# Will this change to a Trainium2 kernel pass its check?

The kernel runs 3 model parts in a row (w2v, aftf, olmo1) on the 8 cores of one Trainium2 chip. It is written with Tile and Bass and kept as a source tree under src/, which a build step joins into one file. The check builds it, runs it in the instruction-level simulator with the race detector on, and compares the outputs with a reference. The source before the change passes.

## The change

~~~diff
--- a/src/aftf/plan.py
+++ b/src/aftf/plan.py
@@ -61,6 +61,5 @@
         m.send(land)
         rest()
         y = env.hold.tile([P, KT, OWN], BF16, "y1")
-        m.add_up(land, self.own.z, y)
-        return y
+        return y, m.add_up(land, self.own.z, y)
 
--- a/src/olmo1/config.py
+++ b/src/olmo1/config.py
@@ -8,6 +8,7 @@
 SENDERS = TOKENS // OWN
 EPS = 1e-6
 OUT = 256
+ASIDE = 24 * 1024
 BLOCK = 512
 KT_HALF = 4
 VECTORS = ["olmo1_g_m"]
--- a/src/olmo1/loads.py
+++ b/src/olmo1/loads.py
@@ -1,5 +1,7 @@
-from src.common.stream import row_tiles
-from src.olmo1.config import BLOCK, HID, HID_TILES, KT_HALF
+from src.common.arena import SLOT_BYTES
+from src.common.base import BF16, P
+from src.common.stream import SLOT, fetch, row_tiles
+from src.olmo1.config import ASIDE, BLOCK, HID, HID_TILES, KT_HALF
 def loads(ins):
     gate, up, down = (row_tiles(ins[f"olmo1_w_{n}"]) for n in ("gate", "up", "down"))
     out = []
@@ -9,9 +11,17 @@
             for q in range(2):
                 first = q * KT_HALF
                 out.append([w[:, at : at + KT_HALF, c] for at in (first, 2 * KT_HALF + first)])
-    return out + [down[:, 2 * i : 2 * i + 2, :] for i in range(HID_TILES // 2)]
+    return out + [down[:, 2 * i : 2 * i + 2, :] for i in range(HID_TILES // 2 - 1)]
+class Aside:
+    def __init__(self, env, behind):
+        self.slot = env.arena.space("mlp", skip=ASIDE, size=SLOT_BYTES).tile([P, SLOT], BF16, "olmo_aside")
+        self.view = self.slot[:].rearrange("p (k n) -> p k n", k=2)
+        src = row_tiles(env.ins["olmo1_w_down"])[:, HID_TILES - 2 : HID_TILES, :]
+        fetch(env, env.tc.alloc_semaphore("olmo_aside"), self.slot, [(self.view, src)], behind=behind)
 class Weights:
     def __init__(self, blocks):
         n = 4 * HID // BLOCK
         self.glu, self.down = blocks[:n], blocks[n:]
+    def load_last(self, env, behind):
+        self.down.append(Aside(env, behind))
 
--- a/src/olmo1/plan.py
+++ b/src/olmo1/plan.py
@@ -1,7 +1,7 @@
 from src.common.base import BF16, D, P
 from src.common.rows import to_rows
 from src.olmo1 import entry, finish, glu
-from src.olmo1.config import HID_TILES, OWN, ROW_TILES, WIDTH
+from src.olmo1.config import ASIDE, HID_TILES, OWN, ROW_TILES, WIDTH
 from src.olmo1.fold import Fold
 from src.olmo1.loads import Weights, loads
 class Olmo1:
@@ -11,7 +11,7 @@
         self.fold = Fold(self.env, self.env.hold, self.weights.glu)
         return self.fold
     def enter(self, y1, land):
-        self.space = self.env.arena.space("mlp")
+        self.space = self.env.arena.space("mlp", size=ASIDE)
         entry.norm_gather(self.env, self.space, y1, land)
         self.rows = to_rows(self.env, self.space, 4, y1[:], OWN, "y1", copies=2)
     def hidden(self, land):
--- a/src/schedule.py
+++ b/src/schedule.py
@@ -45,7 +45,8 @@
         with session(env, SecondLands(env, y0), 13) as lands:
             aftf.second_norm(lands.h2)
             w2v.fill(9)
-            y1 = aftf.mlp(lands.share, fold, lambda: w2v.finish(lands.rest_share))
+            y1, summed = aftf.mlp(lands.share, fold, lambda: w2v.finish(lands.rest_share))
+            olmo1.weights.load_last(env, summed)
             olmo1.enter(y1, lands.unit)
             w2v.add_rest(lands.rest_share)
             first = olmo1.hidden(lands.unit)
~~~

## Review

The diff moves the last olmo1 down block from the weight stream to a slot in the space named mlp, with skip ASIDE, behind a value that add_up returns. Where in src are the spaces of the arena, the function fetch, SLOT_BYTES, add_up and load-related names defined and used?

~~~text
$ grep -rnE 'arena\.space|def space|def fetch|fetch\(|SLOT_BYTES|def add_up|add_up\(|\.mlp\(|weights\.down|alloc_semaphore' src
src/olmo1/plan.py:14:        self.space = self.env.arena.space("mlp")
src/olmo1/plan.py:30:        self.down = glu.Down(self.env, self.weights.down, self.hid)
src/schedule.py:18:    env.hold = env.arena.space("hold")
src/schedule.py:22:    env.stream = Stream(env, env.arena.space("ring").turns(SLOTS, [P, SLOT], BF16, "slot"))
src/schedule.py:30:            side = env.arena.space("lands", skip=SIDE)
src/schedule.py:35:            w2v.mlp(lands, aftf.prepare)
src/schedule.py:48:            y1 = aftf.mlp(lands.share, fold, lambda: w2v.finish(lands.rest_share))
src/common/section.py:4:        self.sem, self.value = env.tc.alloc_semaphore(f"{engine}_count"), 0
src/common/arena.py:4:SLOT_BYTES = 8 * KIB
src/common/arena.py:6:ZONES = dict(hold=12 * KIB, lands=38 * KIB, work=36 * KIB, mlp=4 * SLOT_BYTES, ring=SLOTS * SLOT_BYTES)
src/common/arena.py:23:        return n * SLOT_BYTES
src/common/arena.py:24:    def space(self, zone, skip=0, size=None):
src/common/stream.py:15:def fetch(env, sem, tile, transfers, queue=None, behind=None):
src/common/stream.py:23:        self.sems = [env.tc.alloc_semaphore(f"slot{i}") for i in range(SLOTS)]
src/common/stream.py:40:            fetch(self.env, self.sems[self.loaded % SLOTS], slot, list(zip(block.views, block.srcs)), behind=self.gate)
src/common/lands.py:7:        space = env.arena.space("lands")
src/common/lands.py:19:        nc, space = env.nc, env.arena.space("lands", skip=LONG)
src/common/columns.py:17:        fetch(env, env.tc.alloc_semaphore(f"cols_{group}"), stage, transfers, queue)
src/aftf/near.py:12:        fetch(env, env.tc.alloc_semaphore("pos"), self.pos, [(self.pos[:], src)], env.nc.sync)
src/aftf/mlp.py:9:        work = env.arena.space("work", skip=W2V_BYTES)
src/aftf/mlp.py:31:        env, nc, weights = self.env, self.env.nc, self.weights.down
src/aftf/mlp.py:53:    def add_up(self, lands, z, y):
src/aftf/plan.py:64:        m.add_up(land, self.own.z, y)
src/w2v/output.py:10:def add_up(env, ps, z, y, cols):
src/w2v/plan.py:25:        env, w_o, self.space = self.env, self.weights.w_o, self.env.arena.space("work")
src/w2v/plan.py:73:        output.add_up(env, total[:].rearrange("p (m t) -> p m t", m=KT), self.z, self.y, NEXT)
src/w2v/plan.py:78:        space = env.arena.space("work", skip=self.hids.at - env.arena.base["work"], size=1024)
src/w2v/plan.py:101:            output.add_up(env, total[:].rearrange("p (m t) -> p m t", m=KT), self.z, self.y, cols)
src/w2v/plan.py:102:        self.rest_rows = output.turn_rest(env, env.arena.space("work", skip=REST_AT, size=REST_END - REST_AT), self.y)
src/w2v/plan.py:106:        self.next_rows = output.turn_next(self.env, self.env.arena.space("work", skip=NEXT_BYTES_AT), self.y)
src/w2v/loads.py:11:        space = env.arena.space("mlp")
src/w2v/loads.py:13:        self.sems = [env.tc.alloc_semaphore(f"w2v_mlp{i}") for i in range(2 * n)]
src/w2v/loads.py:21:                fetch(env, self.sems[2 * j + side], tile, [(dst, src)], behind=behind)
src/w2v/attend.py:35:    work, ring = env.arena.space("work"), env.arena.space("ring", skip=env.arena.base_of_slot(2))
src/w2v/attend.py:41:    sems = [*env.stream.lend(9), env.tc.alloc_semaphore("entry"), *weights.sems]
src/w2v/qkv.py:38:            fetch(env, sems(), tile, [(tile[:], env.ins[name][:].rearrange(order, p=P))], env.nc.scalar)
src/w2v/qkv.py:40:        fetch(env, sems(), self.rows, biases, env.nc.scalar)
src/w2v/qkv.py:42:        fetch(self.env, sem, self.raw[j], [(self.raw[j][:], row_runs(self.env.ins[f"w2v_w_{'qkv'[j]}"]))])
src/w2v/entry.py:21:        fetch(self.env, sem, tile, [(tile[:], x[:, at : at + count, :])])
~~~

The grep showed zone mlp as 4 slots of 8 KIB in src/common/arena.py, shared by src/w2v/loads.py line 11 and src/olmo1/plan.py line 14, and fetch in src/common/stream.py line 15. What does fetch do with queue and behind, and how are blocks and slots counted in Stream?

~~~text
$ cat -n src/common/stream.py | sed -n '1,75p'
1	from src.common.arena import SLOTS
2	from src.common.base import P
3	from src.common.order import wait_for
4	SLOT = 4096
5	class Block:
6	    def __init__(self, stream, srcs):
7	        self.stream, self.srcs, self.views, self.slot, self.over = stream, srcs, None, None, False
8	        assert all(s.shape[0] == P for s in srcs) and sum(s.shape[1] * s.shape[2] for s in srcs) <= SLOT
9	    @property
10	    def view(self):
11	        (one,) = self.views
12	        return one
13	    def done(self):
14	        self.stream.release(self)
15	def fetch(env, sem, tile, transfers, queue=None, behind=None):
16	    with env.tc.tile_critical(name="fetch", done={(sem, 16 * len(transfers)): [tile]}):
17	        wait_for(env, env.tc.active_crit_inst, behind)
18	        for dst, src in transfers:
19	            (queue or env.nc.sync).dma_start(dst, src).then_inc(sem, 16)
20	class Stream:
21	    def __init__(self, env, slots):
22	        self.env, self.slots, self.blocks, self.loaded, self.freed = env, slots, [], 0, 0
23	        self.sems = [env.tc.alloc_semaphore(f"slot{i}") for i in range(SLOTS)]
24	        self.gate, self.paused = None, True
25	    def lend(self, count):
26	        return self.sems[:-count-1:-1]
27	    def plan(self, loads):
28	        new = [Block(self, src if isinstance(src, list) else [src]) for src in loads]
29	        self.blocks += new
30	        return new
31	    def fill(self, upto):
32	        while self.loaded < min(upto, len(self.blocks)):
33	            block = self.blocks[self.loaded]
34	            slot, at, block.views = self.slots(), 0, []
35	            block.slot = slot
36	            for src in block.srcs:
37	                _, k, n = src.shape
38	                block.views.append(slot[:, at : at + k * n].rearrange("p (k n) -> p k n", k=k))
39	                at += k * n
40	            fetch(self.env, self.sems[self.loaded % SLOTS], slot, list(zip(block.views, block.srcs)), behind=self.gate)
41	            self.loaded += 1
42	    def release(self, block):
43	        block.over = True
44	        while self.freed < len(self.blocks) and self.blocks[self.freed].over:
45	            self.freed += 1
46	        if not self.paused:
47	            self.fill(self.freed + SLOTS)
48	    def pause(self):
49	        self.paused = True
50	    def more(self, count, gate):
51	        self.gate = gate
52	        assert self.loaded + count <= self.freed + SLOTS
53	        self.fill(self.loaded + count)
54	    def resume(self, gate):
55	        self.paused, self.gate = False, gate
56	        self.fill(self.freed + SLOTS)
57	def row_tiles(w):
58	    return w[:, :].rearrange("(k p) n -> p k n", p=P)
59	def row_runs(w):
60	    return w[:, :].rearrange("(p k) n -> p k n", p=P)
~~~

The grep pointed to src/w2v/loads.py line 11 as another user of zone mlp, with the semaphores w2v_mlp at line 13 and a fetch with behind at line 21. Which tiles lie in mlp there, and at which offsets?

~~~text
$ cat -n src/w2v/loads.py | sed -n '1,50p'
1	from src.common.base import BF16, KT, P
2	from src.common.mlp import BLOCK, TILES
3	from src.common.stream import SLOT, fetch, row_tiles
4	from src.w2v.config import HID
5	def loads(ins):
6	    w_o = row_tiles(ins["w2v_w_o"])
7	    return [w_o[:, 0:4, :], w_o[:, 4:8, :]]
8	class Weights:
9	    def __init__(self, env, blocks):
10	        self.env, self.w_o, n = env, blocks, HID // BLOCK
11	        space = env.arena.space("mlp")
12	        self.mlp = [[space.tile([P, SLOT], BF16, f"w2v_{side}{j}") for side in ("up", "down")] for j in range(n)]
13	        self.sems = [env.tc.alloc_semaphore(f"w2v_mlp{i}") for i in range(2 * n)]
14	    def load_mlp(self, behind):
15	        env, ins = self.env, self.env.ins
16	        up, down = row_tiles(ins["w2v_w_up"]), row_tiles(ins["w2v_w_down"])
17	        for j, tiles in enumerate(self.mlp):
18	            srcs = up[:, :, j * BLOCK : (j + 1) * BLOCK], down[:, j * TILES : (j + 1) * TILES, :]
19	            for side, (tile, src) in enumerate(zip(tiles, srcs)):
20	                dst = tile[:].rearrange("p (k n) -> p k n", k=(KT, TILES)[side])
21	                fetch(env, self.sems[2 * j + side], tile, [(dst, src)], behind=behind)
~~~

The grep pointed to src/aftf/mlp.py line 53 as the add_up whose result the diff now hands on as the behind of the new fetch. What does add_up return, on which engine, and what does the aftf MLP read and write before it?

~~~text
$ cat -n src/aftf/mlp.py | sed -n '1,65p'
1	from src.common.base import ACT, ALU, BF16, CORES, F32, KT, P
2	from src.common.norm import bias_through
3	from src.common.section import free, section, wait
4	from src.aftf.config import HID_TILES, OWN, TOKENS, W2V_BYTES
5	class SharedMlp:
6	    def __init__(self, env, space, weights, h, b_up):
7	        self.env, self.weights, self.h, self.b_up = env, weights, h, b_up
8	        self.hid = space.tile([P, HID_TILES, TOKENS], BF16, "aftf_hid")
9	        work = env.arena.space("work", skip=W2V_BYTES)
10	        self.parts = [work.tile([P, CORES, KT // 2, OWN], BF16, f"aftf_part{i}") for i in range(2)]
11	        self.ups = [env.arena.bank(i, [P, TOKENS], F32, f"aftf_up_ps{i}") for i in range(HID_TILES)]
12	    def biases(self):
13	        env, up = self.env, self.weights.up.view
14	        shift = env.hold.tile([P, KT], BF16, "aftf_shift_m")
15	        env.nc.vector.tensor_copy(shift[:], env.cols["aftf_b_m"])
16	        self.bias = env.hold.tile([P, HID_TILES], F32, "aftf_up_bias")
17	        bias_through(env, 4, lambda i, k: up[:, k, i * P : (i + 1) * P], shift, self.b_up, self.bias[:], "aftf_up_bias")
18	    def up(self):
19	        nc, up, first = self.env.nc, self.weights.up.view, None
20	        for half in range(2):
21	            for i, ps in enumerate(self.ups):
22	                for k in range(half * KT // 2, (half + 1) * KT // 2):
23	                    act = self.h[half][:, :, k % (KT // 2), :]
24	                    mm = nc.tensor.matmul(ps[:], up[:, k, i * P : (i + 1) * P], act, start=k == 0, stop=k == KT - 1, skip_group_check=True)
25	                    first = first or mm
26	                if half:
27	                    nc.scalar.activation(self.hid[:, i, :], ps[:], ACT.Gelu_apprx_tanh, bias=self.bias[:, i : i + 1])
28	        self.weights.up.done()
29	        return first
30	    def down(self):
31	        env, nc, weights = self.env, self.env.nc, self.weights.down
32	        pe, act = env.counters["pe"], env.counters["act"]
33	        banks = [env.arena.bank(b, [P, TOKENS], F32, f"aftf_down_ps{b}") for b in range(HID_TILES)]
34	        emptied = {}
35	        with section(env, "aftf_down", pe, act) as done:
36	            for m in range(KT):
37	                ps, (half, at) = banks[m % len(banks)], divmod(m, KT // 2)
38	                wait(nc.tensor, act, emptied.get(m - len(banks)))
39	                for i in range(HID_TILES):
40	                    w = weights.view[:, i, m * P : (m + 1) * P]
41	                    last = nc.tensor.matmul(ps[:], w, self.hid[:, i, :], start=i == 0, stop=i == HID_TILES - 1)
42	                wait(nc.scalar, pe, pe.up(last))
43	                copy = nc.scalar.copy(self.parts[half][:, :, at, :], ps[:].rearrange("p (s t) -> p s t", t=OWN))
44	                emptied[m] = act.up(copy)
45	                if at == KT // 2 - 1:
46	                    free(done, act, [self.parts[half]])
47	            free(done, pe, [self.hid, weights.slot, *banks])
48	            free(done, act, banks)
49	        weights.done()
50	    def send(self, lands):
51	        flat = "p s m t -> p s (m t)"
52	        self.env.links.scatter([(land[:], part[:].rearrange(flat)) for land, part in zip(lands, self.parts)], "R p S a -> S p R a")
53	    def add_up(self, lands, z, y):
54	        nc, ps, first = self.env.nc, self.env.arena.bank(4, [P, 2, KT // 2 * OWN], F32, "aftf_sum_ps"), None
55	        for half, land in enumerate(lands):
56	            for r in range(CORES):
57	                mm = nc.tensor.matmul(ps[:, half], self.env.consts.identity[:], land[:, r, :], start=r == 0, stop=r == CORES - 1)
58	                first = first or mm
59	        nc.vector.tensor_tensor(y[:].rearrange("p m t -> p (m t)"), ps[:].rearrange("p h c -> p (h c)"), z[:].rearrange("p m t -> p (m t)"), ALU.add)
60	        return first
~~~

The reads answered: fetch issues on sync when no queue is given, after a wait for behind; w2v up and down tiles lie in mlp; add_up returns its first matmul on tensor. Among the hazards are overlap with w2v_down tiles, a lost wait, and queue or ring order. The earlier grep pointed to src/w2v/plan.py lines 78 to 106. Where are the w2v weights read and freed relative to the finish callback?

~~~text
$ cat -n src/w2v/plan.py | sed -n '34,108p'
34	        ahead = own.Part(env, w_o, lands.mix, res, self.z, NEXT, (0,), 3, scratch, None, "w2v_next")
35	        behind = own.Part(env, w_o, lands.mix, res, self.z, REST, (1, 2), 1, scratch, self.side.over(), "w2v_rest")
36	        warm(env, 5, 3.0)
37	        ahead.project()
38	        ahead.add()
39	        behind.project(range(0, KT // 2))
40	        ahead.norm.mean()
41	        behind.project(range(KT // 2, KT))
42	        for block in w_o:
43	            block.done()
44	        ahead.norm.variance()
45	        ahead.finish(self.h_next[:])
46	        env.links.quad_gather(lands.next[:], self.h_next[:].rearrange("p k t -> p (k t)"))
47	        behind.add()
48	        warm(env, 4, 2.0)
49	        behind.norm.mean()
50	        env.stream.more(3, behind.norm.spread())
51	        behind.norm.gained()
52	        behind.norm.root(then=tables.GELU)
53	        normed = behind.finish(self.h_rest[:])
54	        env.links.quad_gather(lands.rest[:], self.h_rest[:].rearrange("p k t -> p (k t)"))
55	        own.add_bias(env, self.z, normed)
56	        self.thirds, self.land = list(range(THIRDS)), lands.rest
57	    def _pass(self, land, cols, acc, banks, space, name):
58	        act, b_up = land[:].rearrange("p q (k t) -> p q k t", k=KT), (self.env.cols.tiles["w2v"], self.env.cols["w2v_b_up"])
59	        n = QUAD * (cols.stop - cols.start)
60	        return Pass(self.env, self.weights.mlp, land, lambda k: act[:, :, k, cols], n, b_up, acc, banks, space, name)
61	    def mlp(self, lands, beside):
62	        env, nc = self.env, self.env.nc
63	        acc = Accumulators(env, (4, 5, 6, 7), QUAD * ODD, "w2v_acc")
64	        self._pass(lands.next, slice(0, ODD), acc, (0, 3), self.scratch, "w2v_next_mlp").run()
65	        parts = self.scratch.tile([P, QUAD, KT, ODD], BF16, "w2v_next_parts")
66	        def keep(ps, m):
67	            copy = nc.vector.tensor_copy if m.start // acc.per % 2 else nc.scalar.copy
68	            copy(parts[:, :, m, :].rearrange("p q m t -> p m q t"), ps.rearrange("p m (q t) -> p m q t", q=QUAD))
69	        acc.drain(keep)
70	        env.links.quad_scatter(lands.next_share[:], parts[:].rearrange("p q m t -> p q (m t)"))
71	        beside()
72	        total = output.total(env, lands.next_share, 0, slice(0, KT * ODD))
73	        output.add_up(env, total[:].rearrange("p (m t) -> p m t", m=KT), self.z, self.y, NEXT)
74	        self._next_third()
75	    def _next_third(self):
76	        env, i = self.env, self.thirds[0]
77	        self.acc = Accumulators(env, (6, 7), QUAD * THIRD, f"w2v_acc{i}")
78	        space = env.arena.space("work", skip=self.hids.at - env.arena.base["work"], size=1024)
79	        self.rest = self._pass(self.land, slice(i * THIRD, (i + 1) * THIRD), self.acc, (0, 5), space, f"w2v_rest_mlp{i}")
80	    def fill(self, count):
81	        while count > 0 and self.thirds:
82	            count -= self.rest.step(count)
83	            if not self.rest.left():
84	                self._keep_third(self.thirds.pop(0))
85	                if self.thirds:
86	                    self._next_third()
87	    def _keep_third(self, i):
88	        nc, parts = self.env.nc, self.rest_parts
89	        def keep(ps, m):
90	            copy = nc.vector.tensor_copy if m.start else nc.scalar.copy
91	            copy(parts[:, :, i, m, :].rearrange("p q m t -> p m q t"), ps.rearrange("p m (q t) -> p m q t", q=QUAD))
92	        self.acc.drain(keep)
93	    def finish(self, land):
94	        self.fill(1000)
95	        self.env.links.quad_scatter(land[:], self.rest_parts[:].rearrange("p q i m t -> p q (i m t)"))
96	    def add_rest(self, land):
97	        env, n = self.env, KT * THIRD
98	        for i in range(THIRDS):
99	            total = output.total(env, land, 5 + i, slice(i * n, (i + 1) * n))
100	            cols = slice(REST.start + i * THIRD, REST.start + (i + 1) * THIRD)
101	            output.add_up(env, total[:].rearrange("p (m t) -> p m t", m=KT), self.z, self.y, cols)
102	        self.rest_rows = output.turn_rest(env, env.arena.space("work", skip=REST_AT, size=REST_END - REST_AT), self.y)
103	    def next_tokens(self):
104	        return self.y[:, :, NEXT]
105	    def turn_next(self):
106	        self.next_rows = output.turn_next(self.env, self.env.arena.space("work", skip=NEXT_BYTES_AT), self.y)
107	    def send_next(self, land, behind):
108	        return output.send_next(self.env, self.next_rows, land, behind)
~~~

src/w2v/plan.py lines 60 and 79 to 95 showed that finish runs the steps still left of the rest passes, which read self.weights.mlp, and then scatters; no explicit free of those tiles stands there. The first hunk of the diff points to src/aftf/plan.py. Where does the finish callback stand in the program order relative to the matmuls of add_up?

~~~text
$ cat -n src/aftf/plan.py | sed -n '28,66p'
28	        norm.variance(load, then=tables.GELU)
29	        own.gather_norm(env, norm, h, land)
30	        self.features = Features(env, space.over(), self.weights, self.bias, land, self.near.turned)
31	    def keys(self):
32	        self.features.keys()
33	        self.env.stream.more(3, self.features.first)
34	        return self.features.first
35	    def mix(self, land, fill):
36	        f = self.features
37	        f.values()
38	        f.turn_keys()
39	        fill(1)
40	        f.denominator()
41	        f.gates()
42	        f.turn_values()
43	        fill(1)
44	        f.mix(self.mixed[:])
45	        self.env.links.scatter([(land[:], self.mixed[:])], "R p (S a) -> S p R a")
46	    def project(self, land):
47	        self.own = own.Own(self.env, self.space.over(), self.x, self.weights.w_o, land)
48	        self.env.stream.more(2, self.own.project())
49	    def second_norm(self, land):
50	        self.own.second_norm()
51	        self.env.links.gather_halves(land, self.own.h)
52	        self.shared = SharedMlp(self.env, self.own.space.over(), self.weights, land, self.env.cols["aftf_b_mup"])
53	    def mlp(self, land, fold, rest):
54	        env, m = self.env, self.shared
55	        m.biases()
56	        fold.step(3)
57	        env.stream.more(3, m.up())
58	        fold.step(3)
59	        m.down()
60	        fold.step(1)
61	        m.send(land)
62	        rest()
63	        y = env.hold.tile([P, KT, OWN], BF16, "y1")
64	        m.add_up(land, self.own.z, y)
65	        return y
~~~

src/aftf/plan.py lines 62 to 64 showed rest() standing before add_up, so the program order puts the w2v rest steps ahead of the returned matmul. src/olmo1/plan.py line 30 hands weights.down to glu.Down. Which attributes of its blocks, such as view, slot and done, does Down use, and which does Aside in the diff lack?

~~~text
$ cat -n src/olmo1/glu.py | sed -n '30,92p'
30	                self._mult(i)
31	        return start
32	    def rest(self, tiles):
33	        env, nc = self.env, self.env.nc
34	        pe, act, dve = (env.counters[n] for n in ("pe", "act", "dve"))
35	        silu_at, mult_at = {}, {}
36	        with section(env, "glu", pe, act, dve) as done:
37	            for i in tiles:
38	                wait(nc.tensor, act, silu_at.get(i - 2))
39	                gate = pe.up(self._products(i, 0)[-1])
40	                wait(nc.tensor, dve, mult_at.get(i - 2))
41	                up = pe.up(self._products(i, 1)[-1])
42	                wait(nc.scalar, dve, mult_at.get(i - 2))
43	                wait(nc.scalar, pe, gate)
44	                silu_at[i] = act.up(self._silu(i))
45	                wait(nc.vector, act, silu_at[i])
46	                wait(nc.vector, pe, up)
47	                mult_at[i] = dve.up(self._mult(i))
48	                if i % TILES == TILES - 1:
49	                    free(done, pe, [b.slot for b in self.blocks[i - TILES + 1 : i + 1]])
50	            free(done, pe, [*self.unit, *self.sides[0], *self.sides[1]])
51	            free(done, act, [*self.sides[0], *self.silus])
52	            free(done, dve, [*self.sides[1], *self.silus, self.hid])
53	        for block in self.blocks[: tiles.stop // TILES * TILES]:
54	            block.done()
55	        return self.hid
56	class Down:
57	    def __init__(self, env, blocks, hid):
58	        self.env, self.blocks, self.hid = env, blocks, hid
59	    def _products(self, t, c, ps):
60	        rows, cols = slice(t * P, (t + 1) * P), slice(c * BANK, (c + 1) * BANK)
61	        def product(i):
62	            w = self.blocks[i // 2].view[:, i % 2, cols]
63	            return self.env.nc.tensor.matmul(ps[:], self.hid[:, i, rows], w, start=i == 0, stop=i == HID_TILES - 1)
64	        return [product(i) for i in range(HID_TILES)]
65	    def _banks(self, t):
66	        return [self.env.arena.bank(4 * (1 - t) + c, [P, BANK], F32, "down_ps") for c in range(WIDTH // BANK)]
67	    def first(self, part):
68	        nc, starts = self.env.nc, []
69	        for c, ps in enumerate(self._banks(0)):
70	            starts.append(self._products(0, c, ps)[-1])
71	            copy = nc.vector.tensor_copy if c % 2 else nc.scalar.copy
72	            copy(part[:, c * BANK : (c + 1) * BANK], ps[:])
73	        return starts[0]
74	    def second(self, part):
75	        env, nc, banks = self.env, self.env.nc, self._banks(1)
76	        pe, act, dve = (env.counters[n] for n in ("pe", "act", "dve"))
77	        with section(env, "down", pe, act, dve) as done:
78	            for c, ps in enumerate(banks):
79	                engine, copy, counter = (nc.vector, nc.vector.tensor_copy, dve) if c % 2 else (nc.scalar, nc.scalar.copy, act)
80	                wait(engine, pe, pe.up(self._products(1, c, ps)[-1]))
81	                counter.up(copy(part[:, c * BANK : (c + 1) * BANK], ps[:]))
82	            free(done, pe, [self.hid, *banks, *(b.slot for b in self.blocks)])
83	            free(done, act, [part, *banks[0::2]])
84	            free(done, dve, [part, *banks[1::2]])
~~~

src/olmo1/glu.py lines 62 and 82 showed that Down uses view and slot, which Aside sets; those lines call no done on these blocks. The diff places Aside in mlp with skip ASIDE, so src/common/arena.py decides the overlap. How does a space place tiles, and does it make a new tile wait for an old one at the same bytes?

~~~text
$ cat -n src/common/arena.py | sed -n '1,80p'
1	from math import prod
2	from concourse import mybir
3	from src.common.base import KIB
4	SLOT_BYTES = 8 * KIB
5	SLOTS = 11
6	ZONES = dict(hold=12 * KIB, lands=38 * KIB, work=36 * KIB, mlp=4 * SLOT_BYTES, ring=SLOTS * SLOT_BYTES)
7	LONG = 6 * KIB
8	SIDE = LONG + 19968
9	LIMIT = 207 * KIB + 768
10	ALIGN = 32
11	BANK_BYTES = 2 * KIB
12	class Arena:
13	    def __init__(self, stack, tc):
14	        assert sum(ZONES.values()) <= LIMIT, sum(ZONES.values())
15	        self.sbuf = stack.enter_context(tc.sbuf_pool(name="arena", bufs=1))
16	        self.psum = stack.enter_context(tc.psum_pool(name="banks", bufs=1))
17	        self.base, at = {}, 0
18	        for name, size in ZONES.items():
19	            self.base[name] = at
20	            at += size
21	    @staticmethod
22	    def base_of_slot(n):
23	        return n * SLOT_BYTES
24	    def space(self, zone, skip=0, size=None):
25	        end = self.base[zone] + (ZONES[zone] if size is None else skip + size)
26	        assert end <= self.base[zone] + ZONES[zone]
27	        return Space(self, zone, self.base[zone] + skip, end)
28	    def bank(self, number, shape, dtype, name):
29	        assert number * BANK_BYTES + prod(shape[1:]) * mybir.dt.size(dtype) <= 8 * BANK_BYTES
30	        return self.psum.tile(shape, dtype, name=name, offset=number * BANK_BYTES)
31	    def banks(self, numbers, shape, dtype, name):
32	        return Turns(lambda i: self.bank(numbers[i % len(numbers)], shape, dtype, name))
33	class Turns:
34	    def __init__(self, make):
35	        self.make, self.count = make, 0
36	    def __call__(self):
37	        self.count += 1
38	        return self.make(self.count - 1)
39	class Space:
40	    def __init__(self, arena, zone, at, end):
41	        self.arena, self.zone, self.at, self.end = arena, zone, at, end
42	    def _take(self, shape, dtype):
43	        at, size = self.at, prod(shape[1:]) * mybir.dt.size(dtype)
44	        self.at += -(-size // ALIGN) * ALIGN
45	        assert self.at <= self.end, f"{self.zone}: {self.at - self.end} bytes too many"
46	        return at
47	    def tile(self, shape, dtype, name):
48	        return self.arena.sbuf.tile(shape, dtype, name=name, offset=self._take(shape, dtype))
49	    def turns(self, n, shape, dtype, name):
50	        places = [self._take(shape, dtype) for _ in range(n)]
51	        return Turns(lambda i: self.arena.sbuf.tile(shape, dtype, name=name, offset=places[i % n]))
52	    def sub(self, size):
53	        at = self.at
54	        self.at += -(-size // ALIGN) * ALIGN
55	        assert self.at <= self.end
56	        return Space(self.arena, self.zone, at, self.at)
57	    def over(self):
58	        return Space(self.arena, self.zone, self.at, self.end)
~~~

src/common/arena.py lines 39 to 48 showed that a space takes bytes in order, asserts its end, and passes fixed offsets to the pool; those lines did not show how the pool orders overlaps. The diff cuts the olmo1 space to ASIDE bytes. Which tiles does src/olmo1/plan.py take from self.space, and when?

~~~text
$ cat -n src/olmo1/plan.py | sed -n '1,60p'
1	from src.common.base import BF16, D, P
2	from src.common.rows import to_rows
3	from src.olmo1 import entry, finish, glu
4	from src.olmo1.config import HID_TILES, OWN, ROW_TILES, WIDTH
5	from src.olmo1.fold import Fold
6	from src.olmo1.loads import Weights, loads
7	class Olmo1:
8	    def __init__(self, env):
9	        self.env, self.weights = env, Weights(env.stream.plan(loads(env.ins)))
10	    def start_fold(self):
11	        self.fold = Fold(self.env, self.env.hold, self.weights.glu)
12	        return self.fold
13	    def enter(self, y1, land):
14	        self.space = self.env.arena.space("mlp")
15	        entry.norm_gather(self.env, self.space, y1, land)
16	        self.rows = to_rows(self.env, self.space, 4, y1[:], OWN, "y1", copies=2)
17	    def hidden(self, land):
18	        self.products = glu.Hidden(self.env, self.space, self.weights.glu, land)
19	        first = self.products.first()
20	        self.env.stream.resume(first)
21	        return first
22	    def send_rows(self, lands, behind):
23	        self.res, self.arrived = finish.residual(self.env, self.space, lands.res, self.rows, behind)
24	        parts = lands.y1.rearrange("(r t) d -> r t d", t=OWN)
25	        return self.env.links.to_first([(lambda r: parts[r], self.rows[:, 0:D])], behind)
26	    def first_half(self):
27	        self.products.rest(range(2, HID_TILES // 2))
28	        self.hid = self.products.rest(range(HID_TILES // 2, HID_TILES))
29	        self.parts = [self.space.tile([P, WIDTH], BF16, f"part{t}") for t in range(ROW_TILES)]
30	        self.down = glu.Down(self.env, self.weights.down, self.hid)
31	        return self.down.first(self.parts[0])
32	    def second_half(self, lands):
33	        env = self.env
34	        finish.send_share(env, lands, self.parts[0], 0, self.arrived)
35	        self.down.second(self.parts[1])
36	        finish.send_share(env, lands, self.parts[1], 1, self.arrived)
37	        for t in range(ROW_TILES):
38	            finish.store(env, lands, finish.add_shares(env, lands, self.res, t), t)
~~~

src/olmo1/plan.py lines 14 to 29 showed the space passed on to entry.norm_gather, to_rows, finish.residual and glu.Hidden, and the part tiles taken from it. The size hazard of 24 * 1024 bytes is open. Which tiles do these functions take from the space, of what shapes, and what are the values of the constants?

~~~text
$ grep -rnE 'space\.(tile|turns|sub|over)\(|^(HID|OWN|WIDTH|HID_TILES|ROW_TILES|TOKENS|KT|KIB|D|P|SENDERS|BANK|TILES|BLOCK)\b.* = |\[P, (n|copies|count|OWN|width|D|TOKENS|HID)|def to_rows|def norm_gather|def residual' src
src/olmo1/config.py:2:TOKENS = 256
src/olmo1/config.py:3:ROW_TILES = TOKENS // P
src/olmo1/config.py:4:WIDTH = 2048
src/olmo1/config.py:5:HID = 1024
src/olmo1/config.py:6:HID_TILES = HID // P
src/olmo1/config.py:7:OWN = 64
src/olmo1/config.py:8:SENDERS = TOKENS // OWN
src/olmo1/config.py:11:BLOCK = 512
src/olmo1/plan.py:29:        self.parts = [self.space.tile([P, WIDTH], BF16, f"part{t}") for t in range(ROW_TILES)]
src/olmo1/fold.py:7:        self.second = space.turns(2, [P, BLOCK], BF16, "fold_second")
src/olmo1/finish.py:3:def residual(env, space, land, rows, behind):
src/olmo1/finish.py:5:    res = space.tile([P, ROW_TILES, OUT], BF16, "olmo_res")
src/olmo1/glu.py:4:TILES = BLOCK // P
src/olmo1/glu.py:8:        self.hid = space.tile([P, HID_TILES, TOKENS], BF16, "olmo_hid")
src/olmo1/glu.py:9:        self.silus = [space.tile([P, TOKENS], F32, f"silu{i}") for i in range(2)]
src/olmo1/glu.py:10:        self.sides = [[env.arena.bank(2 * side + i, [P, TOKENS], F32, f"glu_ps{side}{i}") for i in range(2)] for side in range(2)]
src/olmo1/entry.py:5:def norm_gather(env, space, y1, land):
src/olmo1/entry.py:6:    unit = space.tile([P, KT, OWN], BF16, "olmo_unit")
src/schedule.py:36:            aftf.enter(w2v.next_tokens(), w2v.space.over(), lands.h1, w2v)
src/common/norm.py:11:        self.stats = space.turns(turns, [P, 2, stats], F32, "row_stats")
src/common/norm.py:12:        self.mv = space.turns(turns, [P, most, aggr], F32, "row_mv")
src/common/norm.py:13:        self.minus = space.turns(turns, [P, most], F32, "row_minus")
src/common/norm.py:14:        self.rstd = space.turns(turns, [P, most], F32, "row_rstd")
src/common/norm.py:36:        self.sq = space.tile(wide, BF16, f"{name}_square")
src/common/base.py:3:P = 128
src/common/base.py:6:D = 1024
src/common/base.py:7:KT = D // P
src/common/base.py:16:BANK = 512
src/common/base.py:17:KIB = 1024
src/common/mlp.py:3:BLOCK = 512
src/common/mlp.py:4:TILES = BLOCK // P
src/common/mlp.py:10:        self.new_ups = lambda: [env.arena.bank(b, [P, n], F32, f"{name}_up{b}") for b in banks]
src/common/mlp.py:11:        self.hids = [space.tile([P, n], BF16, f"{name}_hid{i}") for i in range(self.LEAD + 2)]
src/common/lands.py:4:    return [space.tile([P, CORES, KT // 2, 64], BF16, f"{name}{i}") for i in range(2)]
src/common/lands.py:8:        self.rest = space.tile([P, QUAD, KT * 96], BF16, "land_rest")
src/common/lands.py:9:        self.mix = space.tile([P, CORES, 160], BF16, "land_mix")
src/common/lands.py:10:        self.next = space.tile([P, QUAD, KT * 64], BF16, "land_next")
src/common/lands.py:11:        self.next_share = space.tile([P, QUAD, KT * 64], BF16, "land_next_share")
src/common/lands.py:12:        self.h1 = space.tile([P, CORES, KT, 64], BF16, "land_h1")
src/common/lands.py:13:        self.mix1 = space.tile([P, CORES, 64], BF16, "land_mix1")
(103 lines in all)
~~~

The grep gave shapes for unit, hid, silus, parts and res, 40 of 103 lines, and left the row tile and the norm tiles open. src/w2v/plan.py line 60 hands self.weights.mlp to Pass, and the grep showed src/common/mlp.py. Which engine reads the w2v tiles there, and how are they freed or guarded?

~~~text
$ cat -n src/common/mlp.py | sed -n '1,75p'
1	from src.common.base import ACT, BF16, F32, KT, P
2	from src.common.section import free, section, wait
3	BLOCK = 512
4	TILES = BLOCK // P
5	class Pass:
6	    LEAD = 2
7	    def __init__(self, env, weights, h, act, n, b_up, acc, banks, space, name):
8	        self.env, self.weights, self.h, self.act, self.n, self.b_up, self.acc = env, weights, h, act, n, b_up, acc
9	        self.count, self.at = len(weights) * TILES, 0
10	        self.new_ups = lambda: [env.arena.bank(b, [P, n], F32, f"{name}_up{b}") for b in banks]
11	        self.hids = [space.tile([P, n], BF16, f"{name}_hid{i}") for i in range(self.LEAD + 2)]
12	        self.pe, self.act_count = env.counters["pe"], env.counters["act"]
13	    def left(self):
14	        return self.count + self.LEAD - self.at
15	    def run(self):
16	        self.step(self.left())
17	    def step(self, count):
18	        steps = range(self.at, self.at + min(count, self.left()))
19	        self.at += len(steps)
20	        self.gelu_at, self.touched, self.gelus = {}, [], []
21	        self.ups = self.new_ups()
22	        with section(self.env, "mlp", self.pe, self.act_count) as done:
23	            for t in steps:
24	                if t < self.count:
25	                    self._up(t)
26	                if t >= self.LEAD:
27	                    self._down(t - self.LEAD)
28	            free(done, self.pe, self.touched)
29	            free(done, self.act_count, self.gelus)
30	        return len(steps)
31	    def _up(self, t):
32	        nc, ps, hid = self.env.nc, self.ups[t % len(self.ups)], self.hids[t % len(self.hids)]
33	        (j, i), counter = divmod(t, TILES), self.act_count
34	        up = self.weights[j][0]
35	        self.touched += [up, self.h, ps]
36	        self.gelus += [ps, hid, self.b_up[0]]
37	        wait(nc.tensor, counter, self.gelu_at.get(t - len(self.ups)))
38	        for k in range(KT):
39	            w = up[:].rearrange("p (k n) -> p k n", k=KT)[:, k, i * P : (i + 1) * P]
40	            last = nc.tensor.matmul(ps[:], w, self.act(k), start=k == 0, stop=k == KT - 1)
41	        wait(nc.scalar, self.pe, self.pe.up(last))
42	        self.gelu_at[t] = counter.up(nc.scalar.activation(hid[:], ps[:], ACT.Gelu_apprx_tanh, bias=self.b_up[1][:, t : t + 1]))
43	    def _down(self, t):
44	        nc, hid, (j, i) = self.env.nc, self.hids[t % len(self.hids)], divmod(t, TILES)
45	        down = self.weights[j][1]
46	        self.touched += [down, hid, *self.acc.held]
47	        wait(nc.tensor, self.act_count, self.gelu_at.get(t))
48	        for m in range(KT):
49	            start = t == 0 and self.acc.opens_bank(m)
50	            w = down[:].rearrange("p (i n) -> p i n", i=TILES)[:, i, m * P : (m + 1) * P]
51	            last = nc.tensor.matmul(self.acc[m], w, hid[:], start=start, stop=t == self.count - 1, skip_group_check=True)
52	        self.pe.up(last)
~~~

src/common/mlp.py lines 28, 40, 46 and 51 showed that tensor matmuls read the w2v tiles and that free lists them against the pe count. Open are the row and norm sizes within 24 * 1024 bytes and what wait_for does. Which shapes do to_rows and the norm take, and which lines of src/common name copies, wide, space or a dependency?

~~~text
$ grep -rnE 'copies|\bwide\b|Norm\(|env, space|self\.space = |def wait_for|add_.*dep|depend|def free|done\[|done\.|self\.unit =|row_tile|arena\.sbuf|rows = .*tile|_rows"|def run|space\.tile' src
src/olmo1/plan.py:14:        self.space = self.env.arena.space("mlp")
src/olmo1/plan.py:16:        self.rows = to_rows(self.env, self.space, 4, y1[:], OWN, "y1", copies=2)
src/olmo1/plan.py:29:        self.parts = [self.space.tile([P, WIDTH], BF16, f"part{t}") for t in range(ROW_TILES)]
src/olmo1/fold.py:4:    def __init__(self, env, space, blocks):
src/olmo1/finish.py:3:def residual(env, space, land, rows, behind):
src/olmo1/finish.py:5:    res = space.tile([P, ROW_TILES, OUT], BF16, "olmo_res")
src/olmo1/glu.py:6:    def __init__(self, env, space, blocks, unit):
src/olmo1/glu.py:7:        self.env, self.blocks, self.unit = env, blocks, unit
src/olmo1/glu.py:8:        self.hid = space.tile([P, HID_TILES, TOKENS], BF16, "olmo_hid")
src/olmo1/glu.py:9:        self.silus = [space.tile([P, TOKENS], F32, f"silu{i}") for i in range(2)]
src/olmo1/loads.py:1:from src.common.stream import row_tiles
src/olmo1/loads.py:4:    gate, up, down = (row_tiles(ins[f"olmo1_w_{n}"]) for n in ("gate", "up", "down"))
src/olmo1/entry.py:5:def norm_gather(env, space, y1, land):
src/olmo1/entry.py:6:    unit = space.tile([P, KT, OWN], BF16, "olmo_unit")
src/olmo1/entry.py:7:    norm = FeatureNorm(env, space, 3, y1[:], y1, EPS, "olmo_fn")
src/schedule.py:24:def run(tc, ins, outs):
src/common/norm.py:8:    def __init__(self, env, space, most, turns):
src/common/norm.py:30:    def __init__(self, env, space, bank, z, zb, eps, name, gain=None, bias=None, kept=None):
src/common/norm.py:32:        kept, wide = kept or space, [P, KT, self.n]
src/common/norm.py:35:        self.c = kept.tile(wide, F32, f"{name}_centred")
src/common/norm.py:36:        self.sq = space.tile(wide, BF16, f"{name}_square")
src/common/section.py:16:def free(done, counter, tiles, value=None):
src/common/section.py:19:        held = done.setdefault((counter.sem, value), [])
src/common/arena.py:48:        return self.arena.sbuf.tile(shape, dtype, name=name, offset=self._take(shape, dtype))
src/common/arena.py:51:        return Turns(lambda i: self.arena.sbuf.tile(shape, dtype, name=name, offset=places[i % n]))
src/common/stream.py:57:def row_tiles(w):
src/common/mlp.py:11:        self.hids = [space.tile([P, n], BF16, f"{name}_hid{i}") for i in range(self.LEAD + 2)]
src/common/mlp.py:15:    def run(self):
src/common/order.py:5:def wait_for(env, later, earlier):
src/common/order.py:8:        env.tc.add_manual_dep(raw, earlier.ins.name, WAIT, reason="order of the kernel")
src/common/order.py:12:        env.tc.add_manual_dep(later.ins, earlier.ins.name, ORDER, reason="order of the kernel")
src/common/lands.py:4:    return [space.tile([P, CORES, KT // 2, 64], BF16, f"{name}{i}") for i in range(2)]
src/common/lands.py:8:        self.rest = space.tile([P, QUAD, KT * 96], BF16, "land_rest")
src/common/lands.py:9:        self.mix = space.tile([P, CORES, 160], BF16, "land_mix")
src/common/lands.py:10:        self.next = space.tile([P, QUAD, KT * 64], BF16, "land_next")
src/common/lands.py:11:        self.next_share = space.tile([P, QUAD, KT * 64], BF16, "land_next_share")
src/common/lands.py:12:        self.h1 = space.tile([P, CORES, KT, 64], BF16, "land_h1")
src/common/lands.py:13:        self.mix1 = space.tile([P, CORES, 64], BF16, "land_mix1")
src/common/lands.py:21:        self.share = [space.tile([P, CORES, KT // 2 * 64], BF16, f"land_part{i}") for i in range(2)]
src/common/lands.py:22:        self.unit = halves(space, "land_unit")
(118 lines in all)
~~~

The grep showed a centred and a square norm tile and that wait_for adds a WAIT dependency; those lines did not show the row tile's shape or other norm tiles. Overlap and lost wait are closed for the w2v reads on tensor; the size limit stays open. The changed kernel likely passes. Does the check on the changed kernel agree?

## Verdict

1. The change puts the last olmo1 down block at byte 24 * 1024 of zone mlp, with its own semaphore, and limits the space that Olmo1.enter takes to the bytes below.
2. Overlap: src/w2v/loads.py:11-12 takes tiles of 4096 BF16 values, 8 KIB, in order up, down, up, down; the zone holds 4 slots (arena.py:6), so the fourth, w2v_down1, lies there.
3. Guard: src/common/mlp.py:40 and 51 read these tiles on tensor; line 28 frees them against the pe count. src/aftf/plan.py:62-64 calls rest() before add_up, and w2v/plan.py:94 runs the remaining steps. The fetch waits for the first add_up matmul (aftf/mlp.py:57-60). A race is unlikely.
4. Reader: glu.py:62 takes view and line 82 takes slot; both exist on Aside. fetch binds 16 increments to the slot (stream.py:16), and no other use of that semaphore name was printed.
5. Queue: the fetch may hold sync until add_up starts. Later sync work is likely not needed for that matmul; the links' queues were not read, so this is open.
6. Size, the main risk: unit 1024, centred 2048, square 1024, hid 4096, silus 2048, parts 8192 and res 1024 give 19456 of 24576 bytes. The row tile and small norm tiles were not read; they likely fit in the remaining 5120. The size stays open, but is outweighed.

Forecast: passes.

## The check

~~~text
tile_stack_w2v_aftf_olmo1.py: 44 modules, 1655 lines
Relative error of output 0 in the simulator: 3.447e-03
Relative error of output 1 in the simulator: 4.417e-03
Relative error of output 2 in the simulator: 5.464e-03
1 passed
~~~

## What the pass rests on

The check answered that the changed kernel passes. Two things bear on the reuse of the bytes of w2v_down1, and this run isolates neither: the free of touched tiles against the pe count, and the wait of the fetch. The earlier grep pointed to src/common/section.py line 16. How do section and free hand the counted tiles to Tile?

~~~text
$ cat -n src/common/section.py | sed -n '1,40p'
1	from contextlib import contextmanager
2	class Counter:
3	    def __init__(self, env, engine):
4	        self.sem, self.value = env.tc.alloc_semaphore(f"{engine}_count"), 0
5	    def up(self, instruction):
6	        instruction.then_inc(self.sem, 1)
7	        self.value += 1
8	        return self.value
9	@contextmanager
10	def section(env, name, *counters):
11	    done = {}
12	    for counter in counters:
13	        counter.value = 0
14	    with env.tc.tile_critical(name=name, done=done):
15	        yield done
16	def free(done, counter, tiles, value=None):
17	    value = counter.value if value is None else value
18	    if value:
19	        held = done.setdefault((counter.sem, value), [])
20	        held += [t for t in tiles if not any(t is h for h in held)]
21	def wait(engine, counter, value):
22	    if value is not None:
23	        engine.wait_ge(counter.sem, value)
~~~

src/common/section.py lines 10 to 20 showed that free writes tiles into the done map of tile_critical under a semaphore and a value. Still open is what Tile does with a tile absent from done, and how a tile at the bytes of an older one is ordered. Which lines of the Tile source name done, overlap and release?

~~~text
$ grep -rnE 'def tile_critical|done\b.*(tile|sem)|overlap|waiting for tile slot|released tile|after release|implicit.*release' lib/concourse
(library or docs, not printed)
~~~

The search listed library lines and pointed to lib/concourse/tile_rust.pyi line 849, the declaration of tile_critical; it did not yet show what absence from done means. What does the description around that line say of tiles in done, of tiles outside it, and of the end of the section?

~~~text
$ cat -n lib/concourse/tile_rust.pyi | sed -n '845,915p'
(library or docs, not printed)
~~~

The lines at 849 gave the signature of tile_critical without a description; in it, done maps a semaphore and a value to a list of AP, and no rule for absent tiles stands there. What do the documentation pages say of done, and of the release of tiles whose bytes a later tile takes?

~~~text
$ grep -rnE 'done=|`done`|tile slot|release[sd]? .*(tile|slot)|same bytes|offset=' docs
(library or docs, not printed)
~~~

The grep pointed to docs/trainium-docs/programming-models/02-tile.md lines 48 and 62: tiles at overlapping offsets are ordered by Tile through the first write of the later tile. How Tile treats an older tile that is still used after that first write is open. What does the section around lines 44 to 66 say of that case?

~~~text
$ cat -n docs/trainium-docs/programming-models/02-tile.md | sed -n '44,120p'
(library or docs, not printed)
~~~

The page lines 48 and 62 answered: for tiles placed with offset=, the first write of a later tile waits for the last use of the tiles that were written before it on those bytes, and the build stops at a single instruction that reads a tile and writes a second one lying on those bytes; of a whole section these two lines say nothing. src/olmo1/glu.py lines 77 to 84 read the down slots and write part. Does the build refuse Aside placed one slot lower?

The buffer choice guards the life of Aside: skip=ASIDE puts its slot above all bytes of the space that Olmo1.enter takes. One slot lower it covers bytes 16384 to 24576 of mlp. Before part1 lie at least unit 1024, centred 2048, square 1024, hid 4096, silus 2048 and part0 4096 bytes, and part1 ends at 24576 or lower, so part1 overlaps Aside. In src/olmo1/glu.py lines 77 to 84 one section reads Aside and writes part1, whose first write must wait for the last use of Aside. That is likely a cycle.

~~~diff
--- a/src/olmo1/loads.py
+++ b/src/olmo1/loads.py
@@ -14,7 +14,7 @@
     return out + [down[:, 2 * i : 2 * i + 2, :] for i in range(HID_TILES // 2 - 1)]
 class Aside:
     def __init__(self, env, behind):
-        self.slot = env.arena.space("mlp", skip=ASIDE, size=SLOT_BYTES).tile([P, SLOT], BF16, "olmo_aside")
+        self.slot = env.arena.space("mlp", skip=ASIDE - SLOT_BYTES, size=SLOT_BYTES).tile([P, SLOT], BF16, "olmo_aside")
         self.view = self.slot[:].rearrange("p (k n) -> p k n", k=2)
         src = row_tiles(env.ins["olmo1_w_down"])[:, HID_TILES - 2 : HID_TILES, :]
         fetch(env, env.tc.alloc_semaphore("olmo_aside"), self.slot, [(self.view, src)], behind=behind)
~~~

Deadlock at the build: Tile's scheduler likely reports a deadlock on a tile slot, with the part tiles or another olmo1 tile waiting for the release of olmo_aside, before the 8 cores run.

~~~text
tile_stack_w2v_aftf_olmo1.py: 44 modules, 1655 lines
E   concourse.bass_interp.DeadlockException: Deadlock detected!
E   Tile part0_5459 (needed by I-5473, InstTensorCopy from src/olmo1/glu.py:72) is waiting for a slot of tag 'offset=103680 bytes=4096 bufs=1 align_bytes=32' of pool 'arena' (bufs=1); live tiles on the bytes of that tag's free slots: olmo_aside_4015.
E   Tile part1_5460 (needed by I-6477, InstRemoteWaitInc from src/common/section.py:14) is waiting for a slot of tag 'offset=107776 bytes=4096 bufs=1 align_bytes=32' of pool 'arena' (bufs=1); live tiles on the bytes of that tag's free slots: olmo_aside_4015.
E   If tiles on the same bytes must be live at the same time, give one of them other bytes, for example with offset= or a larger ring window.
Core 0 deadlocked waiting for tile slot part0_5459 (space=SB, bytes=524288, tag=Some("offset=103680 bytes=4096 bufs=1 align_bytes=32_arena_95")) in I-5473
Core 0 deadlocked waiting for tile slot part0_5459 (space=SB, bytes=524288, tag=Some("offset=103680 bytes=4096 bufs=1 align_bytes=32_arena_95")) in I-5482
Core 0 deadlocked waiting for tile slot part1_5460 (space=SB, bytes=524288, tag=Some("offset=107776 bytes=4096 bufs=1 align_bytes=32_arena_95")) in I-6477
(cores stuck: [0]; every core's waits and its program are in check.log)
1 failed
~~~

## Why

In the version that passed, olmo_aside lies at byte 24 * 1024 of zone mlp (src/olmo1/loads.py), above the space of part0 and part1 (src/olmo1/plan.py). By docs/trainium-docs/programming-models/02-tile.md, the first write of a tile placed with offset= waits for the last use of tiles written earlier on its bytes. With the slot one place lower, src/olmo1/glu.py:72 writes part0 ahead of section "down" (lines 77 to 84), which still reads Aside and writes part1. The build deadlocked, both parts waiting on bytes where olmo_aside was live; this bears out the placement. The runs do not isolate the free of w2v_down1 or the fetch's wait. In these runs, the kernel passed with the last olmo1 down block on bytes apart from both parts, and the build deadlocked when its slot overlapped both.

Read before the verdict: src/common/stream.py:1-75, src/w2v/loads.py:1-50, src/aftf/mlp.py:1-65, src/w2v/plan.py:34-108, src/aftf/plan.py:28-66, src/olmo1/glu.py:30-92, src/common/arena.py:1-80, src/olmo1/plan.py:1-60, src/common/mlp.py:1-75.
